# Will this change to a Trainium2 kernel pass its check?

The kernel runs 4 model parts in a row (eva02, gmlpl, whispd, pythia410) on the 8 cores of one Trainium2 chip. It is written with Tile and Bass and kept as a source tree under src/, which a build step joins into one file. The check builds it, runs it in the instruction-level simulator with the race detector on, and compares the outputs with a reference. The source before the change passes.

## The change

~~~diff
--- a/src/eva02/attention.py
+++ b/src/eva02/attention.py
@@ -143,5 +143,4 @@
         self.urge_rows()
         self.run(self.n + 1 - self.round)
         self.env.fill.put(self.s, len(self.env.fill.first), (7, 6, 1, 0))
-        warm(self.env, self.s, self.k, 4)
 
--- a/src/gmlpl/output.py
+++ b/src/gmlpl/output.py
@@ -21,7 +21,7 @@
     return [x, y]
 def own_rows(env, s, p, k, w, x, pair):
     ps = Halves(env.arena, pair, c.OWN, 384)
-    ticks = sum_rows(env, s, k, ps, w.land, w.n, 16, [(k.ones[:, :c.OWN], p.bout), (k.ident[:c.OWN, :c.OWN], x)])
-    s.keep(ticks[-1], w.land, p.bout, k.picks[16][0], k.ident, k.ones)
-    copy_halves(env, s, ps, ticks, w.out)
+    ticks = sum_rows(env, s, k, ps, w.land, w.n, 16, [(k.ones[:, :c.OWN], p.bout), (k.ident[:c.OWN, :c.OWN], x[:c.OWN, :c.D])])
+    s.keep(ticks[-1], w.land, p.bout, k.picks[16][0], k.ident, k.ones, x)
+    return lambda: copy_halves(env, s, ps, ticks, w.out)
 
--- a/src/gmlpl/steps.py
+++ b/src/gmlpl/steps.py
@@ -59,8 +59,7 @@
             s.keep(t, w.part)
 def finish(env, k, p, wave, x, pair):
     with Section(env, f"gmlp_out_{wave}") as s:
-        output.own_rows(env, s, p, k, p.w[wave], x[:c.OWN, :c.D], pair)
-        s.keep(s.now("pe"), x)
+        output.own_rows(env, s, p, k, p.w[wave], x, pair)()
 def store(env, w):
     rows = slice(w.tokens.start, w.tokens.stop)
     env.nc.sync.dma_start(out=env.outs[1][rows, :].rearrange("(i p) d -> i p d", p=128), in_=env.y1[w.tiles[0]:w.tiles[-1] + 1])
--- a/src/pythia410/steps.py
+++ b/src/pythia410/steps.py
@@ -20,11 +20,14 @@
         output.gelu(env, s, p, 3, up)
         attention.place(env, s, p, k, 6, got, [ha, hm])
         prime(env, s, k, Act.Exp)
-def attend(env, k, p):
+def attend(env, k, p, beside):
     with Section(env, "pythia_attend") as s:
         output.down(env, s, p, 0, 0, None)
         x, y = attention.weights(env, s, p, k, (5, 6, 2), None, lambda: output.down(env, s, p, 0, 1, None))
-        output.attention(env, s, p, 0, attention.values(env, s, p, k, (4, 5), x, y))
+        t = attention.values(env, s, p, k, (4, 5), x, y)
+        last = beside(s)
+        output.attention(env, s, p, 0, t)
+        last()
 def finish(env, k, p, idle=0):
     with Section(env, "pythia_out") as s:
         warm(env, s, k, idle)
--- a/src/schedule.py
+++ b/src/schedule.py
@@ -16,6 +16,7 @@
 from src.gmlpl import load as gload
 from src.gmlpl import steps as gmlp
 from src.gmlpl.enter import OwnNorm
+from src.gmlpl.output import own_rows
 from src.gmlpl.pieces import Enter, Pieces as GmlpPieces
 from src.gmlpl.plan import Plan as GmlpPlan
 from src.pythia410 import cache as pcache
@@ -56,10 +57,10 @@
         for part in ea.xn:
             m.gather(part[:], SPREAD, a=16)
     gload.rows(env, g, stream, after=ea.rows[-1])
+    wload.attention_weights(env, w, stream)
     with meet(env, "b", eb.land[:]) as m:
         eva.attend(env, pipe)
         m.scatter(eb.part[:], a=16)
-    wload.attention_weights(env, w, stream, after=eb.land)
     with meet(env, "a", ea.st_all[:]) as m:
         eva.gate_and_sums(env, k, e, 2)
         m.gather(ea.st_rows[:], STATS)
@@ -90,9 +91,8 @@
         m.gather(ga.st_rows[:], STATS)
     wenter.residual_rows(env, w)
     eva.store(env, ea)
-    pload.down(env, q, stream, 0)
+    wload.ffn_weights(env, w, stream)
     wload.output_weights(env, w, stream, "o", after=ga.st_all)
-    wload.ffn_weights(env, w, stream)
     gmlp.project_main(env, k, g, "a")
     eva.collect_hidden(env, k, e, "b")
     down = EvaPieces(env, e, k, eb)
@@ -144,7 +144,8 @@
         pythia.turn_keys(env, k, q, pcache.CHUNKS[3:], (4, 5), (0, 1, 2))
         whisp.finish(env, k, w)
         m.gather(w.y2own[:], whisp.TO_ALL)
-    pload.values(env, q, stream, 0, after=w.y)
+    pload.down(env, q, stream, 0, after=w.y)
+    pload.values(env, q, stream, 0)
     pload.values(env, q, stream, 1)
     eva.finish_rest(env, k, e, 1)
     pcache.tables(env, q)
@@ -155,11 +156,10 @@
         eva.pieces(env, len(env.fill.left))
         m.scatter(gb.part[:], a=16)
         m.gather(eb.out[:], TO_DRAM, a=16)
-        pythia.attend(env, k, q)
-        m.scatter(q.part[:], whisp.TO_OWNERS, a=pc.OWN)
         whisp.store(env, w)
         eva.store(env, eb)
-        gmlp.finish(env, k, g, "b", eb.out, 2)
+        pythia.attend(env, k, q, lambda s: own_rows(env, s, g, k, gb, eb.out, 2))
+        m.scatter(q.part[:], whisp.TO_OWNERS, a=pc.OWN)
         m.gather(gb.out[:], TO_DRAM, a=16)
         pythia.finish(env, k, q)
         m.gather(q.yown[:], whisp.TO_ALL)
~~~

## Review

The diff moves the gMLP output sums of wave b into the section pythia_attend, and delays copy_halves until after the last output.attention. This look, from the hunk in src/gmlpl/output.py, asks which PSUM pair Halves takes.

~~~text
$ cat -n src/gmlpl/output.py | sed -n '1,27p'
1	from src.common.own import Halves, copy_halves, sum_rows
2	from src.common.section import wait
3	from src.gmlpl import config as c
4	def partial(env, s, p, w, tokens, rows, pair, out, ready, free=None):
5	    nc, a = env.nc, env.arena
6	    ps = a.pair(pair, c.D // 2, rows)
7	    wait(nc.tensor, free)
8	    for h in range(2):
9	        for m in range(c.CK):
10	            wait(nc.tensor, ready[m] if h == 0 else None)
11	            mm = nc.tensor.matmul(ps[:, h, :], lhsT=w.u[:, m, tokens], rhs=p.wout[:, m, h * 384:(h + 1) * 384], start=m == 0, stop=m == c.CK - 1)
12	        t = s.pe(mm)
13	        if h:
14	            wait(nc.scalar, t)
15	            y = s.act(nc.scalar.copy(out[:, 384:768], ps[:, 1, :]))
16	        else:
17	            wait(nc.vector, t)
18	            x = s.dve(nc.vector.tensor_copy(out[:, 0:384], ps[:, 0, :]))
19	    s.keep([x, y], a.pairs[pair])
20	    s.keep(t, w.u, p.wout)
21	    return [x, y]
22	def own_rows(env, s, p, k, w, x, pair):
23	    ps = Halves(env.arena, pair, c.OWN, 384)
24	    ticks = sum_rows(env, s, k, ps, w.land, w.n, 16, [(k.ones[:, :c.OWN], p.bout), (k.ident[:c.OWN, :c.OWN], x)])
25	    s.keep(ticks[-1], w.land, p.bout, k.picks[16][0], k.ident, k.ones)
26	    copy_halves(env, s, ps, ticks, w.out)
~~~

The diff passes a pair to Halves and uses the names sum_rows and copy_halves in src/gmlpl/output.py. This look, from those names, asks where each is defined and who else calls it, so that the banks of pair 2 can be compared with those used in pythia_attend.

~~~text
$ grep -rnE 'Halves|sum_rows|copy_halves|def pair|own_rows' src
src/gmlpl/output.py:1:from src.common.own import Halves, copy_halves, sum_rows
src/gmlpl/output.py:22:def own_rows(env, s, p, k, w, x, pair):
src/gmlpl/output.py:23:    ps = Halves(env.arena, pair, c.OWN, 384)
src/gmlpl/output.py:24:    ticks = sum_rows(env, s, k, ps, w.land, w.n, 16, [(k.ones[:, :c.OWN], p.bout), (k.ident[:c.OWN, :c.OWN], x)])
src/gmlpl/output.py:26:    copy_halves(env, s, ps, ticks, w.out)
src/gmlpl/steps.py:62:        output.own_rows(env, s, p, k, p.w[wave], x[:c.OWN, :c.D], pair)
src/schedule.py:55:        eva.own_rows(env, k, e, pipe)
src/common/arena.py:41:    def pair(self, i, n=512, rows=128):
src/common/own.py:5:class Halves:
src/common/own.py:23:def sum_rows(env, s, k, ps, land, n, a, seeds):
src/common/own.py:26:def copy_halves(env, s, ps, ticks, out):
src/whispd/steps.py:3:from src.common.own import Halves, add_rows, copy_halves, seed_rows
src/whispd/steps.py:14:        enter.own_rows(env, s, p, k, bias, pair)
src/whispd/steps.py:30:        seed_rows(env, s, Halves(env.arena, 0, c.T, 384), [(k.ones[:, :c.T], p.brow[0]), (k.ident[:c.T, :c.T], p.xb)])
src/whispd/steps.py:37:        ps = Halves(a, 0, c.T, 384)
src/whispd/steps.py:54:        ps = Halves(a, 0, c.OWN, 384)
src/whispd/steps.py:83:        t = seed_rows(env, s, Halves(env.arena, 0, c.OWN, 384), [(k.ones[:, :c.OWN], p.brow[2]), (eye, p.oh), (eye, p.ol)])
src/whispd/steps.py:87:        ps = Halves(env.arena, 0, c.OWN, 384)
src/whispd/steps.py:90:        copy_halves(env, s, ps, ticks, p.y2own)
src/whispd/enter.py:1:from src.common.own import Halves, copy_halves, sum_rows
src/whispd/enter.py:8:def own_rows(env, s, p, k, bias, pair):
src/whispd/enter.py:9:    ps = Halves(env.arena, pair, c.OWN, 384)
src/whispd/enter.py:10:    ticks = sum_rows(env, s, k, ps, p.land, 1, c.OWN, [(k.ones[:, :c.OWN], bias), (k.ident[:c.OWN, :c.OWN], p.x0)])
src/whispd/enter.py:12:    copy_halves(env, s, ps, ticks, p.y1)
src/pythia410/output.py:2:from src.common.own import Halves, copy_halves, sum_rows
src/pythia410/output.py:40:    ps, ones = Halves(env.arena, pair, c.OWN, 512), k.ones[:, :c.OWN]
src/pythia410/output.py:41:    ticks = sum_rows(env, s, k, ps, p.land, 1, c.OWN, [(ones, p.brow[0]), (ones, p.brow[1]), (k.own[c.OWN][:], p.x)])
src/pythia410/output.py:43:    copy_halves(env, s, ps, ticks, p.yown)
src/eva02/config.py:22:def own_rows(wave):
src/eva02/plan.py:47:        t, n, own = zone.take, len(c.WAVES[w]), c.own_rows(w)
src/eva02/steps.py:64:def own_rows(env, k, p, pipe):
src/eva02/own.py:4:from src.common.own import Halves, add_rows, seed_rows
src/eva02/own.py:10:    t = seed_rows(env, s, Halves(env.arena, pair, w.own, 512), [(k.ones[:, :w.own], p.brow[0]), (k.ident[:w.own, :w.own], w.xo)])
src/eva02/own.py:13:    ticks = add_rows(env, s, k, Halves(env.arena, pair, w.own, 512), w.land, w.n, 16)
src/eva02/own.py:18:    ps = Halves(env.arena, pair, w.own, 512)
src/eva02/own.py:38:    t = seed_rows(env, s, Halves(env.arena, pair, 32, 512), seeds)
src/eva02/own.py:43:    ps = Halves(env.arena, pair, 32, 512)
src/eva02/own.py:54:    ps = Halves(env.arena, pair, 16, 512)
~~~

The grep points to src/common/own.py lines 5 to 26 for Halves, sum_rows and copy_halves; own_rows of gMLP is called from src/gmlpl/steps.py line 62. This look asks what Halves takes from the arena, and which semaphores these functions wait on and keep.

~~~text
$ cat -n src/common/own.py | sed -n '1,45p'
1	from src.common.section import wait
2	def pick(k, n, b, a=16):
3	    wide, at = k.picks[a]
4	    return wide[:, at - a * b:at - a * b + a * n]
5	class Halves:
6	    def __init__(self, arena, pair, rows, width):
7	        self.home, self.rows, self.width = arena.pairs[pair], rows, width
8	        self.step = 32 if rows <= 32 else 64 if rows <= 64 else 0
9	    def __getitem__(self, h):
10	        return self.home[self.step * h:self.step * h + self.rows, h, :self.width]
11	    def cols(self, h):
12	        return slice(h * self.width, (h + 1) * self.width)
13	def seed_rows(env, s, ps, seeds):
14	    for i, (lhs, rhs) in enumerate(seeds):
15	        for h in range(2):
16	            mm = env.nc.tensor.matmul(ps[h], lhsT=lhs, rhs=rhs[:, ps.cols(h)], start=i == 0, stop=False)
17	    return s.pe(mm)
18	def add_rows(env, s, k, ps, land, n, a):
19	    for b in range(n):
20	        for h in range(2):
21	            mm = env.nc.tensor.matmul(ps[h], lhsT=pick(k, n, b, a), rhs=land[:, b, ps.cols(h)], start=False, stop=b == n - 1)
22	    return [s.pe(mm)] * 2
23	def sum_rows(env, s, k, ps, land, n, a, seeds):
24	    seed_rows(env, s, ps, seeds)
25	    return add_rows(env, s, k, ps, land, n, a)
26	def copy_halves(env, s, ps, ticks, out):
27	    nc = env.nc
28	    wait(nc.vector, ticks[0])
29	    x = s.dve(nc.vector.tensor_copy(out[:, ps.cols(0)], ps[0]))
30	    wait(nc.scalar, ticks[1])
31	    y = s.act(nc.scalar.copy(out[:, ps.cols(1)], ps[1]))
32	    s.keep([x, y], out, ps.home)
~~~

The first grep shows that pair is defined at src/common/arena.py line 41, which is called with the pair number and a width. This look asks which PSUM tiles stand behind a pair and how single banks share them.

~~~text
$ cat -n src/common/arena.py | sed -n '1,60p'
1	from concourse import mybir
2	BF16, F32, U8 = mybir.dt.bfloat16, mybir.dt.float32, mybir.dt.uint8
3	WIDTH = {BF16: 2, F32: 4, U8: 1}
4	BASE = 16512
5	TOP = 229312
6	HOME = (0, 0, 1, 1, 2, 2, 3, 4)
7	class Zone:
8	    def __init__(self, nc, name, start, end):
9	        self.nc, self.name, self.start, self.end, self.at, self.high = nc, name, start, end, start, start
10	    def take(self, name, shape, dtype=BF16):
11	        size = WIDTH[dtype]
12	        for n in shape[1:]:
13	            size *= n
14	        size = (size + 31) // 32 * 32
15	        assert self.at + size <= self.end, f"zone {self.name}: {name} needs {size} bytes, {self.end - self.at} left"
16	        tensor = self.nc.alloc_sbuf_tensor_at(name, list(shape), dtype, offset=self.at)
17	        self.at += size
18	        self.high = max(self.high, self.at)
19	        return tensor
20	    def rewind(self, to=None):
21	        self.at = self.start if to is None else to
22	class Arena:
23	    def __init__(self, nc, zones):
24	        self.nc = nc
25	        assert nc.sbuf_base <= BASE
26	        self.slab = nc.alloc_sbuf_tensor("arena", [128, TOP - nc.sbuf_base], U8)
27	        at, self.zones = BASE, {}
28	        for name, size in zones:
29	            self.zones[name] = Zone(nc, name, at, at + size)
30	            at += size
31	        assert at <= TOP, f"zones reach {at - TOP} bytes past the end"
32	        self.pairs = [nc.alloc_psum_tensor(f"banks{i}", [128, 1 + (i < 3), 512], F32) for i in range(5)]
33	    def __getitem__(self, name):
34	        return self.zones[name]
35	    def homes(self, banks):
36	        return [self.pairs[i] for i in sorted({HOME[b] for b in banks})]
37	    def bank(self, i, n=512, rows=128):
38	        return self.pairs[HOME[i]][:rows, i % 2 if i < 6 else 0, :n]
39	    def bank16(self, i, n=1024, rows=128):
40	        return self.pairs[HOME[i]][:].bitcast(BF16)[:rows, i % 2 if i < 6 else 0, :n]
41	    def pair(self, i, n=512, rows=128):
42	        return self.pairs[i][:rows, :, :n]
~~~

The diff calls attention.weights with (5, 6, 2) and attention.values with (4, 5) inside pythia_attend, where the gMLP sums on pair 2 are now put. This look, from that hunk, asks which banks those functions use and what their last reader is.

~~~text
$ cat -n src/pythia410/attention.py | sed -n '20,85p'
20	    v = s.act(nc.scalar.copy(p.vt[:], ps[:, 2, :]))
21	    s.keep(t, p.qkv, k.ident)
22	    s.keep(u, p.qd, p.kt)
23	    s.keep(v, p.vt, *env.arena.homes([bank]))
24	def weights(env, s, p, k, banks, ready, beside, free=None):
25	    nc, n = env.nc, 2 * c.B
26	    ps = env.arena.bank(banks[0], c.KEYS, n)
27	    wait(nc.tensor, ready, free)
28	    for b in range(c.B):
29	        mm = nc.tensor.matmul(ps, lhsT=p.qd[:, b, :], rhs=p.kt[:, b, :], start=b == 0, stop=b == c.B - 1)
30	    t = s.pe(mm)
31	    s.keep(t, p.qd, p.kt)
32	    wait(nc.vector, t)
33	    wait(nc.scalar, s.dve(nc.vector.tensor_reduce(out=p.neg[:], in_=ps, axis=AX.X, op=Alu.max, negate=True)))
34	    e = s.act(nc.scalar.activation(out=p.p[:], in_=ps, func=Act.Exp, bias=p.neg[:], accum_out=p.sum[:]))
35	    s.keep(e, p.neg, *env.arena.homes(banks[:1]))
36	    wait(nc.vector, e)
37	    wait(nc.vector, s.dve(nc.vector.reciprocal(p.sum[:], p.sum[:])))
38	    u = s.dve(nc.vector.tensor_scalar(out=p.p[:], in0=p.p[:], scalar1=p.sum[:], scalar2=None, op0=Alu.mult))
39	    beside()
40	    pt, pn = env.arena.bank16(banks[1], n), env.arena.bank16(banks[2], n, 1)
41	    wait(nc.tensor, u)
42	    t0 = s.pe(nc.tensor.transpose(pt, p.p[:, 0:c.PAST], k.ident[:n, :n]))
43	    t1 = s.pe(nc.tensor.transpose(pn, p.p[:, c.PAST:c.KEYS], k.ident[:n, :n]))
44	    wait(nc.vector, t0)
45	    x = s.dve(nc.vector.tensor_copy(p.pt[:], pt))
46	    wait(nc.scalar, t1)
47	    y = s.act(nc.scalar.copy(p.pn[:], pn))
48	    s.keep(t1, p.p, k.ident)
49	    s.keep(x, p.sum, *env.arena.homes(banks[1:2]))
50	    s.keep(y, *env.arena.homes(banks[2:3]))
51	    return x, y
52	def values(env, s, p, k, banks, ready, new_ready):
53	    nc = env.nc
54	    ps = env.arena.bank(banks[0], 2 * c.B).rearrange("p (b h) -> p b h", h=2)
55	    new = env.arena.bank(banks[1], 2 * c.B)
56	    wait(nc.tensor, ready)
57	    for b in range(c.B):
58	        part, at = divmod(b, c.SPLIT[0])
59	        mm = nc.tensor.matmul(ps[:, b, :], lhsT=p.vc[part][:, at, :], rhs=p.pt[:, b::c.B], start=True, stop=True)
60	    wait(nc.tensor, new_ready)
61	    t = s.pe(nc.tensor.matmul(new, lhsT=k.ones[:], rhs=p.pn[:], start=True, stop=True))
62	    wait(nc.vector, t)
63	    for h in range(2):
64	        rows = slice(64 * h, 64 * h + 64)
65	        u = s.dve(nc.vector.tensor_tensor(out=p.new[rows, :], in0=new[rows, h * c.B:(h + 1) * c.B], in1=p.vt[rows, :], op=Alu.mult))
66	    wait(nc.vector, u)
67	    for h in range(2):
68	        rows = slice(64 * h, 64 * h + 64)
69	        u = s.dve(nc.vector.tensor_tensor(out=p.mixt[rows, :], in0=ps[rows, :, h], in1=p.new[rows, :], op=Alu.add))
70	    s.keep(t, *p.vc, p.pt, p.pn, k.ones)
71	    s.keep(u, p.vt, p.new, *env.arena.homes(banks))
72	    return u
~~~

Values with (4, 5) reads both banks of pair 2 on the vector engine until lines 65 and 69, and seed_rows writes pair 2 with no wait. Line 1 of own.py imports wait from src/common/section.py. This look asks whether Section orders instructions within itself.

~~~text
$ cat -n src/common/section.py | sed -n '1,80p'
1	from collections import namedtuple
2	Tick = namedtuple("Tick", "line n")
3	class Line:
4	    def __init__(self, tc, name, step=1):
5	        self.sem, self.step, self.n = tc.alloc_semaphore(name), step, 0
6	    def mark(self, inst):
7	        inst.then_inc(self.sem, self.step)
8	        self.n += self.step
9	        return Tick(self, self.n)
10	    @property
11	    def now(self):
12	        return Tick(self, self.n)
13	def flat(ticks):
14	    for t in ticks:
15	        if isinstance(t, (list, tuple)) and not isinstance(t, Tick):
16	            yield from flat(t)
17	        elif t is not None:
18	            yield t
19	def wait(engine, *ticks):
20	    top = {}
21	    for t in flat(ticks):
22	        if t.n > top.get(t.line, 0):
23	            top[t.line] = t.n
24	    for line, n in top.items():
25	        engine.wait_ge(line.sem, n)
26	class Section:
27	    def __init__(self, env, name):
28	        self.env, self.name, self.done = env, name, {}
29	        self.lines, self.kept, self.used, self.primed = env.lines, {}, {}, None
30	    def __enter__(self):
31	        for line in self.lines.values():
32	            line.n = 0
33	        self.guard = self.env.tc.tile_critical(name=self.name, done=self.done)
34	        self.guard.__enter__()
35	        return self
36	    def __exit__(self, *error):
37	        if error[0] is None:
38	            self.env.fill.settle(self)
39	            for (_, line), (ap, n) in self.kept.items():
40	                self.done.setdefault((line.sem, n), []).append(ap)
41	            for line in self.lines.values():
42	                if line.n:
43	                    self.done.setdefault((line.sem, line.n), [])
44	        return self.guard.__exit__(*error)
45	    def pe(self, inst):
46	        return self.lines["pe"].mark(inst)
47	    def act(self, inst):
48	        return self.lines["act"].mark(inst)
49	    def dve(self, inst):
50	        return self.lines["dve"].mark(inst)
51	    def pool(self, inst):
52	        return self.lines["pool"].mark(inst)
53	    def now(self, name):
54	        return self.lines[name].now
55	    def keep(self, ticks, *tensors):
56	        for tick in flat([ticks]):
57	            for tensor in tensors:
58	                key = tensor.name, tick.line
59	                if tick.n > self.kept.get(key, (None, 0))[1]:
60	                    self.kept[key] = tensor[:], tick.n
~~~

The arena shows that banks 4 and 5 are both halves of pair 2. This look, from the schedule hunks, asks whether the moved loads are ordered by anything, such as an after argument.

~~~text
$ cat -n src/schedule.py | sed -n '30,109p'
30	from src.whispd.plan import Plan as WhispPlan
31	from src.whispd.source import Source
32	ZONES = (("const", 1792), ("front", 43520), ("main", 22528), ("wave_a", 33920), ("wave_b", 44288), ("side", 58496), ("link", 8192))
33	ORDERED = {mybir.EngineType.PE, mybir.EngineType.Activation, mybir.EngineType.DVE, mybir.EngineType.Pool}
34	TO_DRAM = "R (b a) d -> S b (R a) d"
35	def program(env, k, stream, e, g, w, q):
36	    ea, eb, ga, gb = e.w["a"], e.w["b"], g.w["a"], g.w["b"]
37	    pipe = Pipeline(env, e, k, 2)
38	    e.cols2.clear(env)
39	    w.cols.clear(env)
40	    eload.first(env, e, stream)
41	    wload.mask(env, w)
42	    eload.second(env, e, stream)
43	    wload.source(env, w, stream)
44	    eva.project(env, k, e, pipe)
45	    Source(env, w, k, env.fill)
46	    eload.third(env, e, stream)
47	    with meet(env, "a", ea.land[:]) as m:
48	        eva.attend(env, pipe, 4, turn_over=True)
49	        m.scatter(ea.part[:], a=16)
50	    gload.win(env, g, stream, after=ea.land)
51	    eva.columns(env, k, e.cols2, w.cols, warmers=5)
52	    k.select(env)
53	    with meet(env, "a", *[r[:] for r in ea.rows]) as m:
54	        eva.attend(env, pipe, 3)
55	        eva.own_rows(env, k, e, pipe)
56	        for part in ea.xn:
57	            m.gather(part[:], SPREAD, a=16)
58	    gload.rows(env, g, stream, after=ea.rows[-1])
59	    with meet(env, "b", eb.land[:]) as m:
60	        eva.attend(env, pipe)
61	        m.scatter(eb.part[:], a=16)
62	    wload.attention_weights(env, w, stream, after=eb.land)
63	    with meet(env, "a", ea.st_all[:]) as m:
64	        eva.gate_and_sums(env, k, e, 2)
65	        m.gather(ea.st_rows[:], STATS)
66	    eva.low(env, e, "a")
67	    with meet(env, "b", eb.rows[0][:]) as m:
68	        eva.own_norm(env, k, e, "b", 2)
69	        m.gather(eb.xn[0][:], SPREAD, a=16)
70	    eva.pieces(env, 3, (7, 6, 0))
71	    gload.wout(env, g, stream, after=eb.rows[0])
72	    with meet(env, "a", ea.land[:]) as m:
73	        eva.down(env, k, e, "a")
74	        m.scatter(ea.part[:], a=16)
75	    eva.gate_and_seeds(env, k, e, 1)
76	    with meet(env, "a", *[r[:] for r in ga.rows], env.y0[0:2]) as m:
77	        eva.finish(env, k, e, "a", 1, OwnNorm(env, ga))
78	        for part in ga.xn:
79	            m.gather(part[:], SPREAD, a=16)
80	        m.gather(ea.out[:], TO_DRAM, a=16)
81	    last = LastSlot(env, e, k, eb, 0)
82	    with meet(env, "b", eb.st_all[:]) as m:
83	        eva.gate(env, k, e, "b", [1], (0, 2))
84	        eva.gate_last(env, last)
85	        gmlp.ahead(env, k, g)
86	        eva.finish_last(env, last)
87	        m.gather(eb.st_rows[:], STATS)
88	    with meet(env, "a", ga.st_all[:]) as m:
89	        gmlp.project_in(env, k, g, "a", main=False)
90	        m.gather(ga.st_rows[:], STATS)
91	    wenter.residual_rows(env, w)
92	    eva.store(env, ea)
93	    pload.down(env, q, stream, 0)
94	    wload.output_weights(env, w, stream, "o", after=ga.st_all)
95	    wload.ffn_weights(env, w, stream)
96	    gmlp.project_main(env, k, g, "a")
97	    eva.collect_hidden(env, k, e, "b")
98	    down = EvaPieces(env, e, k, eb)
99	    down.down(env.fill)
100	    with meet(env, "a", w.land[:, 0, :], ga.land[:], w.xb[:], env.y1[0:2], eb.land[:, 0:2, :], w.mg[:]) as m:
101	        gmlp.mix(env, k, g, lambda s: normalize(env, s, eb, None))
102	        m.scatter(g.part3[:], whisp.TO_OWNERS, a=wc.OWN)
103	        gmlp.partials(env, k, g)
104	        m.scatter(ga.part[:], a=16)
105	        whisp.enter_rows(env, k, w, g.bout, 1)
106	        m.gather(w.y1[:], whisp.TO_ALL)
107	        eva.pieces(env, 2, (7, 5))
108	        gmlp.finish(env, k, g, "a", ea.out, 1)
109	        m.gather(ga.out[:], TO_DRAM, a=16)
~~~

The hunk at line 144 of src/schedule.py moves pload.down behind whisp.finish, and the hunk at line 155 moves pythia.attend. This look asks which meet holds these calls, and in which order the scatters, gathers and stores now stand.

~~~text
$ cat -n src/schedule.py | sed -n '110,172p'
110	        pload.keys(env, q, stream, pcache.CHUNKS[:3], after=w.xb)
111	        whisp.self_norm(env, k, w)
112	        m.scatter(eb.part[:, 0:2, :], a=16)
113	        whisp.self_attend(env, k, w)
114	        m.gather(w.mix[:], STATS)
115	    down.rest(env.fill)
116	    enter = Enter(env, g, k, gb)
117	    with meet(env, "a", gb.rows[0][:], w.pays[:]) as m:
118	        norm = OwnNorm(env, gb)
119	        eva.finish(env, k, e, "b", 2, norm)
120	        whisp.cross_enter(env, k, w, lambda s: norm.apply(s, eb.out, None))
121	        m.gather(gb.xn[0][:], SPREAD, a=16)
122	        whisp.cross_attend(env, k, w)
123	        m.scatter(w.pay[:], "R (S a) n -> S a R n", a=wc.OWN)
124	    wload.output_weights(env, w, stream, "co", after=w.mixt)
125	    pload.keys(env, q, stream, pcache.CHUNKS[3:])
126	    pload.attention_weights(env, q, stream, after=w.pays)
127	    pload.down(env, q, stream, 1)
128	    with meet(env, "a", w.xn[:], gb.st_all[:], eb.land[:, 2:3, :]) as m:
129	        whisp.join(env, k, w, enter)
130	        m.gather(w.xn2[:], whisp.TO_ALL)
131	        m.gather(gb.st_rows[:], STATS)
132	        m.scatter(eb.part[:, 2:3, :], a=16)
133	    pload.up(env, q, stream, after=w.xn)
134	    pload.bias_rows(env, q, stream)
135	    gmlp.store(env, ga)
136	    eva.columns(env, k, q.cols)
137	    pythia.turn_keys(env, k, q, pcache.CHUNKS[:3], warmers=3)
138	    pcache.clear(env, q)
139	    with meet(env, "a", w.land[:, 0, :], w.y[:]) as m:
140	        whisp.feed_forward(env, k, w)
141	        m.scatter(w.pd[:], whisp.TO_OWNERS, a=wc.OWN)
142	        whisp.seed_finish(env, k, w)
143	        gmlp.norm_gate(env, k, g, "b")
144	        pythia.turn_keys(env, k, q, pcache.CHUNKS[3:], (4, 5), (0, 1, 2))
145	        whisp.finish(env, k, w)
146	        m.gather(w.y2own[:], whisp.TO_ALL)
147	    pload.values(env, q, stream, 0, after=w.y)
148	    pload.values(env, q, stream, 1)
149	    eva.finish_rest(env, k, e, 1)
150	    pcache.tables(env, q)
151	    GmlpPieces(env, g, k, gb).output(env.fill)
152	    eva.pieces(env, 3)
153	    with meet(env, "a", gb.land[:], env.y0[2:5], q.land[:, 0, :], env.y1[2:4], q.y[:]) as m:
154	        pythia.tokens(env, k, q, w.y)
155	        eva.pieces(env, len(env.fill.left))
156	        m.scatter(gb.part[:], a=16)
157	        m.gather(eb.out[:], TO_DRAM, a=16)
158	        pythia.attend(env, k, q)
159	        m.scatter(q.part[:], whisp.TO_OWNERS, a=pc.OWN)
160	        whisp.store(env, w)
161	        eva.store(env, eb)
162	        gmlp.finish(env, k, g, "b", eb.out, 2)
163	        m.gather(gb.out[:], TO_DRAM, a=16)
164	        pythia.finish(env, k, q)
165	        m.gather(q.yown[:], whisp.TO_ALL)
166	    gmlp.store(env, gb)
167	    pythia.store(env, q)
168	def run(tc, ins, outs):
169	    env = Env(tc, ins, outs, ZONES)
170	    nc = env.nc
171	    env.y0 = nc.dram_tensor("y0_all", [ec.SLOTS, 128, ec.D], dt.bfloat16)
172	    env.y1 = nc.dram_tensor("y1_all", [gc.TILES, 128, gc.D], dt.bfloat16)
~~~

Section marks ticks by hand, and line 33 of section.py opens tile_critical. Open hazards: pair 2 overwritten before its vector readers end, early loads over live SBUF, and a stuck queue. This look asks where tile_critical stands in lib/concourse.

~~~text
$ grep -rnE 'tile_critical|critical section|in_critical' lib/concourse
(library or docs, not printed)
~~~

The grep points to lib/concourse/tile_rust.pyi line 849 for tile_critical; it did not show what is ordered inside a body. This look, from that line and line 33 of section.py, asks what the contract says of done.

~~~text
$ cat -n lib/concourse/tile_rust.pyi | sed -n '849,915p'
(library or docs, not printed)
~~~

Those lines gave the signature of tile_critical with done, and did not show whether instructions inside the body are synchronised. The lines of own.py hold no wait ahead of seed_rows. This look, from the name tile_critical, asks what the pages in docs/ say of synchronisation inside the body.

~~~text
$ grep -rnE 'tile_critical|inside a critical|PSUM.*(race|detector)' docs
(library or docs, not printed)
~~~

Line 118 of docs/trainium-docs/programming-models/02-tile.md says that Tile puts no waits of its own among the instructions of a body; line 206 of 02-psum.md, that the detector checks bank and quadrant. Still open are the moved loads: this look asks where their tiles and stream order are set.

~~~text
$ grep -rnE 'def (down|values|ffn_weights|attention_weights|output_weights|start|free_when)\(|class Stream|after is not None|if after|after\)|rewind\(|take\(.*(wd|ffn|wdown|down|fc|wup)' src
src/gmlpl/plan.py:29:            a["wave_" + w].rewind()
src/gmlpl/load.py:7:    stream.load([(p.win, p.win[:, :, i, :], by_k(s("gmlpl_w_in0")[:, bass.ds(me * c.CH + i * c.INNER, c.CH)])) for i in (1, 0)], after=after)
src/gmlpl/load.py:17:    stream.load([(p.wpos, p.wpos[:], s("gmlpl_w_pos0").rearrange("(i p) n -> p i n", p=128))], small, p.cols.loads(), after=after)
src/gmlpl/load.py:19:    stream.load([(p.wout, p.wout[:], env.src("gmlpl_w_out0").rearrange("(j p) n -> p j n", p=128))], after=after)
src/common/arena.py:20:    def rewind(self, to=None):
src/common/stream.py:2:class Stream:
src/common/stream.py:12:            if after is not None:
src/common/stream.py:22:                if after is not None:
src/whispd/source.py:39:    def values(self, s, bank, i):
src/whispd/plan.py:26:        a["side"].rewind(at)
src/whispd/plan.py:33:        a["side"].rewind(at)
src/whispd/plan.py:46:        zone.rewind(env.main_free)
src/whispd/plan.py:50:        zone.rewind(at)
src/whispd/plan.py:53:        zone.rewind(at)
src/whispd/plan.py:56:        zone.rewind(after)
src/whispd/plan.py:61:        zone.rewind(at)
src/whispd/plan.py:80:        zone.rewind(start)
src/whispd/plan.py:82:        zone.rewind(start)
src/whispd/plan.py:85:        zone.rewind(start)
src/whispd/plan.py:87:        zone.rewind(start)
src/whispd/load.py:11:def attention_weights(env, p, stream, after=None):
src/whispd/load.py:16:        [(p.brow[i], p.brow[i][:], s("whispd_b_" + n).unsqueeze(0)) for i, n in enumerate(("o", "co", "down"))], after=after)
src/whispd/load.py:17:def ffn_weights(env, p, stream, after=None):
src/whispd/load.py:18:    stream.load([(p.wup, p.wup[:], by_k(env, "up"))], [(p.wdown, p.wdown[:], by_k(env, "down"))], after=after)
src/whispd/load.py:19:def output_weights(env, p, stream, name, after=None):
src/whispd/load.py:21:    stream.load([(tile, tile[:], by_k(env, name))], after=after)
src/whispd/cross_attention.py:34:    def values(h):
src/pythia410/output.py:22:def down(env, s, p, pair, h, ready, free=None):
src/pythia410/plan.py:9:        zone.rewind()
src/pythia410/plan.py:13:        zone.rewind(env.block_diagonal)
src/pythia410/plan.py:15:        a["front"].rewind()
src/pythia410/plan.py:17:        self.wdown = [None, a["front"].take("p_wdown1", [128, c.FK, c.D // 2])]
src/pythia410/plan.py:19:        a["front"].rewind(env.gmlp_positions[0])
src/pythia410/plan.py:20:        self.wdown[0] = a["front"].take("p_wdown0", [128, c.FK, c.D // 2])
src/pythia410/plan.py:23:        zone.rewind()
src/pythia410/plan.py:35:        zone.rewind(env.whisp_source[0])
src/pythia410/plan.py:38:        zone.rewind(env.whisp_outputs)
src/pythia410/plan.py:42:        zone.rewind(env.main_free)
src/pythia410/plan.py:47:        zone.rewind(env.whisp_y[1])
src/pythia410/attention.py:52:def values(env, s, p, k, banks, ready, new_ready):
(54 lines in all)
~~~

The grep placed p_wdown0 at line 20 of src/pythia410/plan.py, whispd's load functions in src/whispd/load.py and class Stream in src/common/stream.py, but it did not show which SBUF tiles are live there; that hazard stays open. The pair 2 hazard is decided by lines read. The question for this check is whether the race detector reports it in pythia_attend.

## Verdict

1. The change moves the gMLP wave b sums (own_rows, pair 2) from the section gmlp_out_b into pythia_attend, right after attention.values, and moves several weight loads.
2. Banks: HOME in src/common/arena.py line 6 puts banks 4 and 5 in pair 2. attention.values with (4, 5) writes them from PE (lines 59 and 61 of src/pythia410/attention.py), and DVE reads them at lines 65 and 69; u at line 69 marks the last read.
3. Before, gmlp_out_b was a separate section, and values kept pair 2 until u (line 71), so Tile could order the sections.
4. Now both lie in one body. Section adds no wait, and 02-tile.md line 118 says that Tile adds none between the instructions of a body. own_rows calls sum_rows, and seed_rows (src/common/own.py lines 13 to 17) issues PE matmuls into pair 2 with no wait. t, which is u, goes to output.attention only after beside(s).
5. PE can therefore overwrite both banks while DVE reads them. 02-psum.md line 206 says that the detector reports unordered accesses of two engines to one bank and quadrant. This hazard should fire.
6. Queue order: the sends keep the order of the destinations on line 153 of src/schedule.py, so a deadlock there is unlikely.
7. Still open: the SBUF lifetimes and stream order of the moved loads, which were not read; they weigh less than step 5.

Forecast: data race.

## The check

~~~text
tile_stack_eva02_gmlpl_whispd_pythia410.py: 50 modules, 2727 lines
E   concourse.bass_interp.WorkerRaceCondition: Worker process crashed during simulation: 1 (exit code 1), 2 (exit code 1), 3 (exit code 1), 4 (exit code 1), 5 (exit code 1), 6 (exit code 1), 7 (exit code 1), 8 (exit code 1)
E   Worker 1 raised bass_rust.PsumBankConflict: PSUM bank conflict (core 0): DVE READ(banks2) and the earlier PE WRITE(banks2) both use PSUM bank 5, partitions 32-63, and nothing orders them: the earlier instruction is PE instruction #1276 and engine DVE is only synchronized with PE instructions through #1274. Two engines may not access one 2048-byte PSUM bank within the same 32-partition quadrant at the same time, reads included and whether or not their bytes overlap (here partitions 32-63 on PE and 0-63 on DVE): the bank is one single-ported RAM per partition and the hardware does not arbitrate. On trn2 the NEFF runs to completion and NRT reports TRAINIUM_NC_ERROR_TYPE_PSUM_COLLISION (NRT_EXEC_COMPLETED_WITH_ERR, code 1004), a colliding read can return corrupted data and a colliding Activation or DVE write is mostly dropped; measured for every pairing of a PE write, an Activation read or write and a DVE read or write in one block, clean across quadrants and across banks. Order the two with a semaphore wait, or put them on different banks. (neuron-cc's scheduler fences such pairs, i
E   Prior Instruction I-3445 :  PE Matmult out=[dt.float32@banks2_set+33280:[[1024, 32], [1, 384]]] in=[dt.bfloat16@timed_kernel/g_bout_225_set+384:[[768, 1], [1, 384]], dt.bfloat16@timed_kernel/ones_row_99_set:[[128, 1], [1, 32]]] start_tensor_calc=True stop_tensor_calc=False tile_size=(32, 32) tile_position=(0, 32)  layer=timed_kernel
E   Current Instruction I-3439 : DVE TensorTensor wait:S[line_pe]>=249 out=[dt.float32@timed_kernel/p_new_360_set:[[48, 64], [1, 48]]] in=[dt.float32@banks2_set+512:[[1024, 64], [1, 48]], dt.bfloat16@timed_kernel/p_vt_354_set:[[48, 64], [1, 48]]] op=AluOpType.mult  update:S[line_dve]++1 layer=timed_kernel
E   Prior WRITE AP: PhysicalAccessPattern(ap=[[1024, 32], [1, 384]], offset=33280, dtype=dt.float32, dynamic_ap_info=None, memref='banks2', memsetref='banks2_set', shape_register=None, bass_ap=None)
E   Current READ AP: PhysicalAccessPattern(ap=[[1024, 64], [1, 48]], offset=512, dtype=dt.float32, dynamic_ap_info=None, memref='banks2', memsetref='banks2_set', shape_register=None, bass_ap=None)
E   Prior Instruction Traceback:
E     File "test_sim_stack_eva02_gmlpl_whispd_pythia410.py", line 1161, in test_tile_stack_eva02_gmlpl_whispd_pythia410
E       _rtest()
E     File "test_sim_stack_eva02_gmlpl_whispd_pythia410.py", line 867, in test_tile_stack_eva02_gmlpl_whispd_pythia410
E       _ret = tile_stack_eva02_gmlpl_whispd_pythia410_kernel(tc, ins, outs)
E     File "src/main.py:9, in tile_stack_eva02_gmlpl_whispd_pythia410_kernel
E       schedule__run(tc, ins, outs)
E     File "src/schedule.py:180, in schedule__run
E       schedule__program(env, k, stream, e, g, w, q)
E     File "src/schedule.py:161, in schedule__program
E       pythia410_steps__attend(env, k, q, lambda s: gmlpl_output__own_rows(env, s, g, k, gb, eb.out, 2))
E     File "src/pythia410/steps.py:28, in pythia410_steps__attend
E       last = beside(s)
E     File "src/schedule.py:161, in <lambda>
E       pythia410_steps__attend(env, k, q, lambda s: gmlpl_output__own_rows(env, s, g, k, gb, eb.out, 2))
E     File "src/gmlpl/output.py:24, in gmlpl_output__own_rows
E       ticks = common_own__sum_rows(env, s, k, ps, w.land, w.n, 16, [(k.ones[:, :gmlpl_config__OWN], p.bout), (k.ident[:gmlpl_config__OWN, :gmlpl_config__OWN], x[:gmlpl_config__OWN, :gmlpl_config__D])])
E     File "src/common/own.py:24, in common_own__sum_rows
E       common_own__seed_rows(env, s, ps, seeds)
E     File "src/common/own.py:16, in common_own__seed_rows
E       mm = env.nc.tensor.matmul(ps[h], lhsT=lhs, rhs=rhs[:, ps.cols(h)], start=i == 0, stop=False)
E   Current Instruction Traceback:
E     File "test_sim_stack_eva02_gmlpl_whispd_pythia410.py", line 1161, in test_tile_stack_eva02_gmlpl_whispd_pythia410
E       _rtest()
E     File "test_sim_stack_eva02_gmlpl_whispd_pythia410.py", line 867, in test_tile_stack_eva02_gmlpl_whispd_pythia410
E       _ret = tile_stack_eva02_gmlpl_whispd_pythia410_kernel(tc, ins, outs)
E     File "src/main.py:9, in tile_stack_eva02_gmlpl_whispd_pythia410_kernel
E       schedule__run(tc, ins, outs)
E     File "src/schedule.py:180, in schedule__run
E       schedule__program(env, k, stream, e, g, w, q)
E     File "src/schedule.py:161, in schedule__program
E       pythia410_steps__attend(env, k, q, lambda s: gmlpl_output__own_rows(env, s, g, k, gb, eb.out, 2))
E     File "src/pythia410/steps.py:27, in pythia410_steps__attend
E       t = pythia410_attention__values(env, s, p, k, (4, 5), x, y)
E     File "src/pythia410/attention.py:65, in pythia410_attention__values
E       u = s.dve(nc.vector.tensor_tensor(out=p.new[rows, :], in0=new[rows, h * pythia410_config__B:(h + 1) * pythia410_config__B], in1=p.vt[rows, :], op=pythia410_attention__Alu.mult))
E   (The other workers' errors are in this exception's `raised`, and on stderr.)
1 failed
~~~

## Finding the cause

The answer is yes: the detector names banks2, with the DVE read at line 65 of src/pythia410/attention.py against the PE write of seed_rows at line 16 of src/common/own.py. A remedy may be another pair. This look, from the calls output.down and output.attention in the hunk, asks which pairs they hold across the sums.

~~~text
$ cat -n src/pythia410/output.py | sed -n '1,46p'
1	from concourse.mybir import ActivationFunctionType as Act
2	from src.common.own import Halves, copy_halves, sum_rows
3	from src.common.section import wait
4	from src.pythia410 import config as c
5	def up(env, s, p, bank, ready, free=None):
6	    nc = env.nc
7	    ps = env.arena.bank(bank, c.FK * c.B).rearrange("p (m b) -> p m b", m=c.FK)
8	    wait(nc.tensor, ready, free)
9	    for m in range(c.FK):
10	        for kt in range(c.KT):
11	            mm = nc.tensor.matmul(ps[:, m, :], lhsT=p.wup[:, kt, m * 128:(m + 1) * 128], rhs=p.hm[:, kt, :], start=kt == 0, stop=kt == c.KT - 1)
12	    t = s.pe(mm)
13	    s.keep(t, p.wup, p.hm)
14	    return t
15	def gelu(env, s, p, bank, ready):
16	    nc = env.nc
17	    ps = env.arena.bank(bank, c.FK * c.B).rearrange("p (m b) -> p m b", m=c.FK)
18	    wait(nc.scalar, ready)
19	    for m in range(c.FK):
20	        u = s.act(nc.scalar.activation(out=p.hid[:, m, :], in_=ps[:, m, :], func=Act.Gelu_apprx_tanh, bias=p.cols("b_up", m)))
21	    s.keep(u, p.hid, p.cols.cols, *env.arena.homes([bank]))
22	def down(env, s, p, pair, h, ready, free=None):
23	    nc = env.nc
24	    ps = env.arena.pair(pair, 512, c.B)
25	    wait(nc.tensor, ready, free)
26	    for m in range(c.FK):
27	        nc.tensor.matmul(ps[:, h, :], lhsT=p.hid[:, m, :], rhs=p.wdown[h][:, m, :], start=m == 0, stop=False)
28	def attention(env, s, p, pair, ready):
29	    nc = env.nc
30	    ps = env.arena.pair(pair, 512, c.B)
31	    wait(nc.tensor, ready)
32	    ticks = [s.pe(nc.tensor.matmul(ps[:, h, :], lhsT=p.mixt[:], rhs=p.wo[:, h * 512:(h + 1) * 512], start=False, stop=True)) for h in range(2)]
33	    wait(nc.vector, ticks[0])
34	    a = s.dve(nc.vector.tensor_copy(p.part[:, 0:512], ps[:, 0, :]))
35	    wait(nc.scalar, ticks[1])
36	    b = s.act(nc.scalar.copy(p.part[:, 512:1024], ps[:, 1, :]))
37	    s.keep(ticks[1], p.hid, *p.wdown, p.mixt, p.wo)
38	    s.keep([a, b], p.part, env.arena.pairs[pair])
39	def finish(env, s, p, k, pair):
40	    ps, ones = Halves(env.arena, pair, c.OWN, 512), k.ones[:, :c.OWN]
41	    ticks = sum_rows(env, s, k, ps, p.land, 1, c.OWN, [(ones, p.brow[0]), (ones, p.brow[1]), (k.own[c.OWN][:], p.x)])
42	    s.keep(ticks[1], p.land, p.x, *p.brow, k.picks[c.OWN][0], k.own[c.OWN], k.ones)
43	    copy_halves(env, s, ps, ticks, p.yown)
~~~

The diff calls down and attention with pair 0, at lines 25, 26 and 29 of the changed src/pythia410/steps.py; weights with bank 2 lies in pair 1, and values waits for its last ACT reader. Pair 1 is thus free there. This look, from the earlier grep, asks which region holds p_wdown0, whose load moved.

~~~text
$ cat -n src/pythia410/plan.py | sed -n '1,55p'
1	from src.common.arena import F32
2	from src.common.columns import Columns
3	from src.common.norm import NormBuffers
4	from src.pythia410 import config as c
5	class Plan:
6	    def __init__(self, env, k):
7	        a, s = env.arena, env.src
8	        zone = a["wave_a"]
9	        zone.rewind()
10	        self.kt = zone.take("p_kt", [128, c.B, c.KEYS])
11	        self.kc = [zone.take(f"p_kc{i}", [128, c.CHUNK, c.COLS]) for i in range(c.B // c.CHUNK)]
12	        assert zone.at <= env.block_diagonal
13	        zone.rewind(env.block_diagonal)
14	        self.qd = zone.take("p_qd", [128, c.B, 2 * c.B])
15	        a["front"].rewind()
16	        self.vc = [a["front"].take(f"p_vc{i}", [128, n, c.COLS]) for i, n in enumerate(c.SPLIT)]
17	        self.wdown = [None, a["front"].take("p_wdown1", [128, c.FK, c.D // 2])]
18	        assert a["front"].at <= env.gmlp_weights
19	        a["front"].rewind(env.gmlp_positions[0])
20	        self.wdown[0] = a["front"].take("p_wdown0", [128, c.FK, c.D // 2])
21	        assert a["front"].at <= env.gmlp_positions[1]
22	        zone = a["side"]
23	        zone.rewind()
24	        t = zone.take
25	        self.wqkv = t("p_wqkv", [128, c.KT, 3, c.COLS])
26	        self.wo = t("p_wo", [128, c.D])
27	        self.bqkv = t("p_bqkv", [1, 3, c.COLS])
28	        self.cs = t("p_cs", [c.B, 2, c.ROT])
29	        self.tab = t("p_tab", [c.B, 2, 4, c.ROT])
30	        self.ha = t("p_ha", [128, c.KT, c.B])
31	        self.hm = t("p_hm", [128, c.KT, c.B])
32	        vec = [(n, s("pythia410_" + n), 128) for n in ("g_a", "b_a", "g_m", "b_m", "b_up")]
33	        self.cols = Columns(env, zone, "p", 6, vec)
34	        assert zone.at <= env.whisp_kept
35	        zone.rewind(env.whisp_source[0])
36	        self.brow = [t(f"p_brow{i}", [1, c.D]) for i in range(2)]
37	        assert zone.at <= env.whisp_source[1]
38	        zone.rewind(env.whisp_outputs)
39	        self.wup = t("p_wup", [128, c.KT, c.FF])
40	        self.hid = t("p_hid", [128, c.FK, c.B])
41	        zone = a["main"]
42	        zone.rewind(env.main_free)
43	        t = zone.take
44	        self.part = t("p_part", [c.B, c.D])
45	        self.land = t("p_land", [c.B, 1, c.D])
46	        assert zone.at <= env.whisp_y[0]
47	        zone.rewind(env.whisp_y[1])
48	        self.x = t("p_x", [c.B, c.D])
49	        self.xn = t("p_xn", [c.B, c.D])
50	        self.ln = NormBuffers(zone, "p_ln", c.B, c.D, k.power)
51	        self.rt = t("p_rt", [c.B, 4, 4, c.ROT], F32)
52	        self.qkv = t("p_qkv", [c.B, 3, c.COLS])
53	        self.vt = t("p_vt", [128, c.B])
54	        self.neg = t("p_neg", [2 * c.B, 1], F32)
55	        self.sum = t("p_sum", [2 * c.B, 1], F32)
~~~

Lines 19 to 21 of src/pythia410/plan.py place p_wdown0 within gmlp_positions; the load now comes later than before, and those lines did not show a conflict. The one printed error, of worker 1, is on pair 2. The question for this run is whether pair 1 cures it and whether any other fault remains.

PsumBankConflict names banks2: the DVE read at src/pythia410/attention.py line 65 and the PE write by seed_rows, src/common/own.py line 16, called from beside(s) at src/pythia410/steps.py line 28. attention.values with (4, 5) puts both its results in pair 2, and own_rows was given pair 2 at src/schedule.py line 161. Both lie in one tile_critical body, between whose instructions Tile adds no waits (02-tile.md line 118), and seed_rows has none, so nothing makes PE hold its writes until DVE has read. The change set this off by putting the sums into the same section. In pair 1, attention.weights used bank 2; its ACT reader gives y, for which PE waits at attention.py line 60, before beside. output.down and output.attention hold pair 0. Pair 1 therefore needs no further wait.

~~~diff
--- a/src/schedule.py
+++ b/src/schedule.py
@@ -158,7 +158,7 @@
         m.gather(eb.out[:], TO_DRAM, a=16)
         whisp.store(env, w)
         eva.store(env, eb)
-        pythia.attend(env, k, q, lambda s: own_rows(env, s, g, k, gb, eb.out, 2))
+        pythia.attend(env, k, q, lambda s: own_rows(env, s, g, k, gb, eb.out, 1))
         m.scatter(q.part[:], whisp.TO_OWNERS, a=pc.OWN)
         m.gather(gb.out[:], TO_DRAM, a=16)
         pythia.finish(env, k, q)
~~~

The conflict on banks2 should be gone, since the gMLP sums are written to banks1, whose ACT reader PE has awaited. The kernel likely passes; the remaining risk is a fault from the moved weight loads, whose stream order was not read.

~~~text
tile_stack_eva02_gmlpl_whispd_pythia410.py: 50 modules, 2727 lines
Relative error of output 0 in the simulator: 5.331e-03
Relative error of output 1 in the simulator: 6.434e-03
Relative error of output 2 in the simulator: 7.832e-03
Relative error of output 3 in the simulator: 8.294e-03
1 passed
~~~

## Why

In the changed kernel, `own_rows` in `src/gmlpl/output.py` sums into PSUM pair 2 after `attention.values`, inside the section `pythia_attend`. `HOME` in `src/common/arena.py` puts banks 4 and 5 of `values` in that pair. DVE reads them at lines 65 and 69 of `src/pythia410/attention.py`, while `seed_rows` in `src/common/own.py` starts PE matmuls there without waiting for tick `u`. The check raised `PsumBankConflict` on banks2, naming the line 65 read and the `seed_rows` write. The patched run, changed only from pair 2 to pair 1, passed; no run kept pair 2 and added a wait.

In these runs, wave b's sums failed in pair 2 within the section of its unawaited DVE reads, and held in pair 2 in their own section before the change, and in pair 1, whose ACT reader PE awaits through `y` at line 60 of `attention.py`.

Read before the verdict: src/gmlpl/output.py:1-27, src/common/own.py:1-45, src/common/arena.py:1-60, src/pythia410/attention.py:20-85, src/common/section.py:1-80, src/schedule.py:30-109, src/schedule.py:110-172, lib/concourse/tile_rust.pyi:849-915.
